# Will this change to a Trainium2 kernel pass its check?

The kernel runs 3 model parts in a row (dcn, ernie, nllbd) on the 8 cores of one Trainium2 chip. It is written with Tile and Bass and kept as a source tree under src/, which a build step joins into one file. The check builds it, runs it in the instruction-level simulator with the race detector on, and compares the outputs with a reference. The source before the change passes.

## The change

~~~diff
--- a/src/ernie/attention.py
+++ b/src/ernie/attention.py
@@ -23,10 +23,13 @@
                 st.mm(ps[:, lo:b1], st.consts.ident[:], mask[:, lo - masked:b1 - masked], False, True)
         softmax.negated_max(st, self.top, ps[:, :keys])
         softmax.exps(st, ps[:, :keys], self.probs[:, :keys], self.sum, self.top)
+        self.done = st.lanes.tau
+    def normalized(self):
+        keys = self.keys
+        self.st.nc.vector.reciprocal(out=self.inv, in_=self.sum)
+        self.st.nc.vector.tensor_scalar(out=self.probs[:, :keys], in0=self.probs[:, :keys], scalar1=self.inv, scalar2=None, op0=ALU.mult)
     def turned(self, tp, pt):
         st, nc, keys, rows = self.st, self.st.nc, self.keys, slice(self.rt * P, (self.rt + 1) * P)
-        nc.vector.reciprocal(out=self.inv, in_=self.sum)
-        nc.vector.tensor_scalar(out=self.probs[:, :keys], in0=self.probs[:, :keys], scalar1=self.inv, scalar2=None, op0=ALU.mult)
         for k in range(-(-keys // P)):
             w = min(P, keys - k * P)
             st.turn(tp[:w, k, :], self.probs[:, k * P:k * P + w])
@@ -43,17 +46,20 @@
             tile = Tile(st, ph, j, rt, count)
             tile.scores(score_tile(count))
             count += 1
-            yield None
             if before:
+                yield max(0, before.done - st.lanes.t)
                 pt = yield from finish(st, ph, before, pt, banks)
             before = tile
-    yield None
+    yield max(0, before.done - st.lanes.t)
     yield from finish(st, ph, before, pt, banks)
 def finish(st, ph, tile, pt, banks):
     nc, kvall, j = st.nc, st.t["ernie.kvall"], tile.j
     if tile.rt == 0:
         pt = st.arena.sb(f"ernie.pt{j % 2}")
     key_tiles = -(-tile.keys // P)
+    st.lanes.tau = tile.done
+    tile.normalized()
+    yield None
     tile.turned(banks.take([P, key_tiles, P], BF, "pt"), pt)
     yield 0
     if tile.rt == TILES - 1:
--- a/src/ernie/mlp.py
+++ b/src/ernie/mlp.py
@@ -2,7 +2,6 @@
 from src.common.config import ACT, ALU, BLOCK, CORES, F32, HT, P, PAIRS, QUARTER, tile_cols
 from src.ernie.config import HID, PHASES
 from src.ernie.enter import inverse_rms
-from src.ernie.oproj import send_h
 FT = 2 * HT
 def gate_up(st, j, banks, rows_banks):
     nc, sb = st.nc, st.arena.sb
@@ -12,8 +11,6 @@
     yield "w:ernie_w_up"
     yield f"hall{j}"
     rows = None
-    if 0 < j < PHASES["b"][-1]:
-        send_h(st, j + 1)
     for n in range(HID):
         ps = banks.take([P, 2, QUARTER], F32, "mlp")
         for k in range(FT):
--- a/src/ernie/oproj.py
+++ b/src/ernie/oproj.py
@@ -44,8 +44,8 @@
     by_quarter = lambda x: x.rearrange("p n (j i) -> p n j i", i=BLOCK)
     nc.vector.tensor_tensor(out=h[:].rearrange("p j n i -> p n j i"), in0=by_quarter(xm[:]), op=ALU.mult,
                             in1=ps[:].rearrange("p (j i) -> p j i", i=BLOCK).unsqueeze(1).to_broadcast([P, HT, t // BLOCK, BLOCK]))
-    send_h(st, 1)
-def send_h(st, j):
-    h = st.t["ernie.hb"][:, j - 1, :, :]
-    st.lanes.later(1500, lambda: st.ex.to_all(st.t[f"ernie.hall{j}"][:], h, f"hall{j}", repeat="R p n f -> S p R n f"))
+    yield None
+    for i, j in enumerate(PHASES["b"]):
+        st.ex.to_all(st.t[f"ernie.hall{j}"][:], h[:, i, :, :], f"hall{j}", repeat="R p n f -> S p R n f")
+        yield 2000
 
--- a/src/schedule.py
+++ b/src/schedule.py
@@ -29,7 +29,8 @@
     st.pair, st.side = st.pid // 2, st.pid % 2
     st.lanes = Lanes()
     st.nc = nc = Timed(nc, st.lanes)
-    st.lanes.patience = dict.fromkeys(("xgbp", "stbp", "kvb", "mixb0", "mixb1", "mixb2", "msbp", "hall1", "hall2", "hall3", "parts1", "parts2", "parts3"), 8000)
+    st.lanes.patience = dict.fromkeys(("xgbp", "stbp", "kvb", "mixb0", "mixb1", "mixb2", "msbp"), 8000)
+    st.lanes.patience |= dict.fromkeys(("hall1", "hall2", "hall3", "parts1", "parts2", "parts3"), 3000)
     y0 = nc.dram_tensor("y0_staged", [1024, D], BF)[:, :]
     y1 = nc.dram_tensor("y1_staged", [768, D], BF)[:, :]
     with tc.sbuf_pool(name="arena", bufs=1) as sbuf, tc.psum_pool(name="banks", bufs=1) as psum, tc.manual_schedule():
@@ -102,7 +103,7 @@
     yield from enter.enter(st, side, "b")
     yield from qkv.qkv(st, "b", ((2, 288), (3, 0), (0, 0), (1, 0), (2, 0)), [range(0, 3), range(3, 6), range(6, 8)], side)
     st.lanes.signal("qkv")
-    yield "handed"
+    yield "y.3"
     yield from qkv.keys(st, "b", side)
     yield from attention.attention(st, "b", lambda i: st.arena.ps(i % 2 * 2, [128, 1024], qkv.F32, "s"), side)
     st.lanes.signal("attended")
@@ -113,7 +114,7 @@
     st.stream.add("qkv", nllbd.LOADS)
     memory.start(st)
     st.stream.run()
-    yield "attended"
+    yield "mem"
     st.stream.add("end", nllbd.LOADS)
     st.stream.run()
 def stores(st, y0):
~~~

## Review

The change moves the softmax normalisation, replaces send_h by direct to_all sends, and alters what two lanes yield on. What does src/schedule.py do with lanes, patience and stages?

~~~text
$ cat -n src/schedule.py | sed -n '1,80p'
1	from src.common import consts, exchange, rsqrt
2	from src.common.arena import Arena, Banks
3	from src.common.config import BF, D
4	from src.common.consts import Consts, warm_up
5	from src.common.lanes import Lanes
6	from src.common.stream import Stream
7	from src.common.timed import Timed
8	from src.dcn import cross, deep, load
9	from src.dcn import out as dcn_out
10	from src.dcn import plan as dcn
11	from src.dcn.config import VECTORS as DCN_VECTORS
12	from src.ernie import attention, enter, mlp, oproj, qkv, tables
13	from src.ernie import out as ernie_out
14	from src.ernie import plan as ernie
15	from src.ernie.config import PHASES
16	from src.ernie.config import VECTORS as ERNIE_VECTORS
17	from src.nllbd import attention as nllbd_attention
18	from src.nllbd import ffn, fold, memory
19	from src.nllbd import plan as nllbd
20	from src.nllbd.config import VECTORS as NLLBD_VECTORS
21	ORDER = ["first", "start", dcn.STAGE, "qkv", "attn", "end", "last"]
22	LOADS = [*dcn.LOADS, *ernie.LOADS, *nllbd.LOADS]
23	SHARED = [*dcn.SHARED, *ernie.SHARED, *nllbd.SHARED]
24	BUFFERS = [*consts.BUFFERS, *rsqrt.BUFFERS, *dcn.BUFFERS, *ernie.BUFFERS, *nllbd.BUFFERS, *SHARED, *(load.buffer for load in LOADS)]
25	SLOTS = dcn.SLOTS + ernie.SLOTS + nllbd.SLOTS
26	def run(st):
27	    tc, nc = st.tc, st.nc
28	    st.pid = nc.partition_id()
29	    st.pair, st.side = st.pid // 2, st.pid % 2
30	    st.lanes = Lanes()
31	    st.nc = nc = Timed(nc, st.lanes)
32	    st.lanes.patience = dict.fromkeys(("xgbp", "stbp", "kvb", "mixb0", "mixb1", "mixb2", "msbp", "hall1", "hall2", "hall3", "parts1", "parts2", "parts3"), 8000)
33	    y0 = nc.dram_tensor("y0_staged", [1024, D], BF)[:, :]
34	    y1 = nc.dram_tensor("y1_staged", [768, D], BF)[:, :]
35	    with tc.sbuf_pool(name="arena", bufs=1) as sbuf, tc.psum_pool(name="banks", bufs=1) as psum, tc.manual_schedule():
36	        st.arena = Arena(tc, sbuf, psum, BUFFERS, ORDER)
37	        st.stream = Stream(st)
38	        st.consts = Consts(st)
39	        load.start(st)
40	        loads(st)
41	        shared = []
42	        for name, *_ in SHARED:
43	            st.t[name] = st.arena.sb(name)
44	            shared.append(st.t[name])
45	        nllbd.reuse(st)
46	        with exchange.open_exchange(tc, [*shared, y0, y1], SLOTS, st.lanes) as ex:
47	            st.ex = ex
48	            first(st)
49	            lanes(st, y0, y1)
50	            st.lanes.run()
51	            print("LANES", int(st.lanes.t), sorted((int(v), k) for k, v in st.lanes.events.items()))
52	def loads(st):
53	    DCN_VECTORS.load(st, st.nc.scalar)
54	    tables.start(st)
55	    ERNIE_VECTORS.load(st, st.nc.scalar)
56	    NLLBD_VECTORS.load(st, st.nc.scalar)
57	    st.stream.add("start", dcn.LOADS)
58	    st.stream.run()
59	    st.stream.add("start", ernie.LOADS)
60	    st.stream.run()
61	    ffn.start(st)
62	def first(st):
63	    warm_up(st, 7, 36)
64	    rsqrt.constants(st)
65	    nllbd_attention.start(st)
66	    load.turn(st, Banks(st.arena, (0, 1)))
67	    st.lanes.t = st.lanes.tau = 12000
68	def lanes(st, y0, y1):
69	    bank = lambda *b: Banks(st.arena, b)
70	    st.lanes.add(1, cross.lane(st, bank(0, 1), bank(6, 7)))
71	    st.lanes.add(2, deep.lane(st, bank(2, 3, 4, 5)))
72	    st.lanes.add(3, tables.lane(st, bank(6, 7)))
73	    st.lanes.add(2, dcn_out.lane(st, bank(4), y0))
74	    st.lanes.add(1, urgent(st, bank(5, 6, 7), y1))
75	    st.lanes.add(3, steady(st, bank(0, 1, 2, 3), bank(4), y1))
76	    st.lanes.add(0, later_loads(st))
77	    st.lanes.add(4, memory.lane(st, bank(4)))
78	    st.lanes.add(2, fold.lane(st, bank(4)))
79	    st.lanes.add(6, stores(st, y0))
80	    for ph, js in PHASES.items():
~~~

Lines 1 to 80 set patience by name and give steady banks 0 to 3 and 4, urgent banks 5 to 7, memory and fold bank 4. What do the remaining lines give for later_loads and the signals?

~~~text
$ cat -n src/schedule.py | sed -n '80,150p'
80	    for ph, js in PHASES.items():
81	        for j in js:
82	            st.lanes.add(5, ernie_out.lane(st, ph, j, bank(4), y1, st.outs[1]))
83	def urgent(st, banks, y1):
84	    yield "y"
85	    yield from enter.enter(st, banks, "a")
86	    yield from qkv.qkv(st, "a", ((6, 0), (6, 64), (5, 0)), [range(8)], Banks(st.arena, (7,)))
87	    yield from qkv.keys(st, "a", banks)
88	    yield from attention.attention(st, "a", lambda i: banks.take([128, 512], qkv.F32, "s"), banks)
89	    yield from oproj.oproj(st, "a", banks, banks)
90	    yield from mlp.mlp(st, "a", banks, Banks(st.arena, (4,)))
91	    st.lanes.signal("handed")
92	    small, wide = Banks(st.arena, (5,)), Banks(st.arena, (6, 7))
93	    yield from nllbd_attention.self_attention(st, small, wide)
94	    yield from ffn.project(st, wide, small, 1, "o", lambda: [st.t["nllbd.mix1"][:]], "mix1")
95	    yield from nllbd_attention.cross_attention(st, small, wide, 6)
96	    yield from ffn.project(st, wide, small, 2, "co", lambda: [st.t["nllbd.mix2"][:]], "mix2")
97	    yield from ffn.up(st, small, wide)
98	    yield from ffn.project(st, wide, small, 3, "down", lambda: [st.t["nllbd.hid"][:, k, :] for k in range(4)], "hid")
99	    yield from ffn.store(st, wide, st.outs[2])
100	def steady(st, main, side, y1):
101	    yield "shared"
102	    yield from enter.enter(st, side, "b")
103	    yield from qkv.qkv(st, "b", ((2, 288), (3, 0), (0, 0), (1, 0), (2, 0)), [range(0, 3), range(3, 6), range(6, 8)], side)
104	    st.lanes.signal("qkv")
105	    yield "handed"
106	    yield from qkv.keys(st, "b", side)
107	    yield from attention.attention(st, "b", lambda i: st.arena.ps(i % 2 * 2, [128, 1024], qkv.F32, "s"), side)
108	    st.lanes.signal("attended")
109	    yield from oproj.oproj(st, "b", main, side)
110	    yield from mlp.mlp(st, "b", main, side)
111	def later_loads(st):
112	    yield "y"
113	    st.stream.add("qkv", nllbd.LOADS)
114	    memory.start(st)
115	    st.stream.run()
116	    yield "attended"
117	    st.stream.add("end", nllbd.LOADS)
118	    st.stream.run()
119	def stores(st, y0):
120	    yield "y0"
121	    by_engine = lambda x: x.rearrange("(e r) d -> e (r d)", e=8)
122	    st.nc.sync.dma_start(out=by_engine(st.outs[0][:, :]), in_=by_engine(y0), cond=st.pid == 0)
~~~

The schedule lines showed later_loads adding the end stage of nllbd.LOADS to the stream after an event. How does arena.py place buffers and order a new tenant after the old one?

~~~text
$ cat -n src/common/arena.py | sed -n '1,80p'
1	import math
2	from concourse import mybir
3	BANKS, BANK_BYTES = 8, 2048
4	SBUF_BYTES = 212_480
5	ALIGN = 64
6	def size_of(shape, dtype):
7	    return -(-math.prod(shape[1:]) * mybir.dt.size(dtype) // ALIGN) * ALIGN
8	def pack(buffers, order):
9	    at = {stage: i for i, stage in enumerate(order)}
10	    spans = [(at[first], at[last], size_of(shape, dtype), name) for name, shape, dtype, first, last in buffers]
11	    placed, offsets = [], {}
12	    for a, b, size, name in sorted(spans, key=lambda s: (s[0] - s[1], -s[2])):
13	        place = 0
14	        for lo, hi in sorted((o, o + n) for x, y, n, o in placed if not (y < a or b < x)):
15	            if place + size <= lo:
16	                break
17	            place = max(place, hi)
18	        placed.append((a, b, size, place))
19	        offsets[name] = place
20	        assert place + size <= SBUF_BYTES, f"SBUF plan: {name} ends at {place + size}"
21	    return offsets
22	class Arena:
23	    def __init__(self, tc, sbuf, psum, buffers, order):
24	        self.tc, self.sbuf, self.psum = tc, sbuf, psum
25	        self.offsets = pack(buffers, order)
26	        self.shapes = {b[0]: (b[1], b[2]) for b in buffers}
27	        self.count = 0
28	    def sb(self, name):
29	        shape, dtype = self.shapes[name]
30	        tag = name.replace(".", "_")
31	        return self.sbuf.tile(list(shape), dtype, name=tag, tag=tag, offset=self.offsets[name])
32	    def ps(self, bank, shape, dtype, name="ps"):
33	        assert math.prod(shape[1:]) * mybir.dt.size(dtype) <= (BANKS - bank) * BANK_BYTES
34	        self.count += 1
35	        tag = f"{name}_{self.count}"
36	        return self.psum.tile(list(shape), dtype, name=tag, tag=tag, offset=bank * BANK_BYTES)
37	class Banks:
38	    def __init__(self, arena, banks):
39	        self.arena, self.banks, self.at = arena, list(banks), 0
40	    def take(self, shape, dtype, name="acc"):
41	        bank = self.banks[self.at % len(self.banks)]
42	        self.at += 1
43	        return self.arena.ps(bank, shape, dtype, name)
~~~

The diff touches normalisation order inside attention. What tiles do the scores, exps, reciprocal, scaling and turned steps use in src/ernie/attention.py, and are they double buffered?

~~~text
$ cat -n src/ernie/attention.py | sed -n '1,80p'
1	from src.common import softmax
2	from src.common.config import ALU, BF, BLOCK, F32, P, QUARTER
3	from src.ernie.config import E, HEADS, PHASES
4	ROWS = HEADS * BLOCK
5	TILES = ROWS // P
6	class Tile:
7	    def __init__(self, st, ph, j, rt, index):
8	        self.st, self.ph, self.j, self.rt = st, ph, j, rt
9	        self.keys = QUARTER * (j + 1)
10	        self.probs = st.arena.sb(f"ernie.p{index % 2}")
11	        sm = st.arena.sb(f"ernie.sm{index % 4}")
12	        self.top, self.sum, self.inv = (sm[:, i:i + 1] for i in range(3))
13	    def scores(self, ps):
14	        st, j, keys = self.st, self.j, self.keys
15	        kt, mask = st.t["ernie.kt"], st.t["ernie.mask"][:, self.rt, :, :].rearrange("p g i -> p (g i)")
16	        q = st.t[f"ernie.q{self.ph}"][:, j - PHASES[self.ph][0], :, :].rearrange("p h i -> p (h i)")[:, self.rt * P:(self.rt + 1) * P]
17	        masked = keys - QUARTER
18	        for b0 in range(0, keys, 512):
19	            b1 = min(keys, b0 + 512)
20	            lo = max(b0, masked)
21	            st.mm(ps[:, b0:b1], q, kt[:, b0:b1], True, lo >= b1)
22	            if lo < b1:
23	                st.mm(ps[:, lo:b1], st.consts.ident[:], mask[:, lo - masked:b1 - masked], False, True)
24	        softmax.negated_max(st, self.top, ps[:, :keys])
25	        softmax.exps(st, ps[:, :keys], self.probs[:, :keys], self.sum, self.top)
26	    def turned(self, tp, pt):
27	        st, nc, keys, rows = self.st, self.st.nc, self.keys, slice(self.rt * P, (self.rt + 1) * P)
28	        nc.vector.reciprocal(out=self.inv, in_=self.sum)
29	        nc.vector.tensor_scalar(out=self.probs[:, :keys], in0=self.probs[:, :keys], scalar1=self.inv, scalar2=None, op0=ALU.mult)
30	        for k in range(-(-keys // P)):
31	            w = min(P, keys - k * P)
32	            st.turn(tp[:w, k, :], self.probs[:, k * P:k * P + w])
33	        full = keys // P
34	        nc.scalar.copy(out=pt[:, :full, rows], in_=tp[:, :full, :])
35	        if keys % P:
36	            nc.scalar.copy(out=pt[:keys % P, full, rows], in_=tp[:keys % P, full, :])
37	def attention(st, ph, score_tile, banks):
38	    js = PHASES[ph]
39	    st.t[f"ernie.mix{ph}"] = st.arena.sb(f"ernie.mix{ph}")
40	    before, pt, count = None, None, 0
41	    for j in js:
42	        for rt in range(TILES):
43	            tile = Tile(st, ph, j, rt, count)
44	            tile.scores(score_tile(count))
45	            count += 1
46	            yield None
47	            if before:
48	                pt = yield from finish(st, ph, before, pt, banks)
49	            before = tile
50	    yield None
51	    yield from finish(st, ph, before, pt, banks)
52	def finish(st, ph, tile, pt, banks):
53	    nc, kvall, j = st.nc, st.t["ernie.kvall"], tile.j
54	    if tile.rt == 0:
55	        pt = st.arena.sb(f"ernie.pt{j % 2}")
56	    key_tiles = -(-tile.keys // P)
57	    tile.turned(banks.take([P, key_tiles, P], BF, "pt"), pt)
58	    yield 0
59	    if tile.rt == TILES - 1:
60	        yield None
61	        mix, at = st.t[f"ernie.mix{ph}"], j - PHASES[ph][0]
62	        out = banks.take([P, ROWS], F32, "av")
63	        for k in range(key_tiles):
64	            w = min(P, tile.keys - k * P)
65	            st.mm(out[:], kvall[:w, k, E:], pt[:w, k, :], k == 0, k == key_tiles - 1)
66	        nc.vector.tensor_copy(out=mix[:, at, :, :].rearrange("p h i -> p (h i)"), in_=out[:])
67	        send = lambda: st.ex.to_partner(st.t[f"ernie.mix{ph}p"][:, at, :, :], mix[:, at, :, :], f"mix{ph}{at}")
68	        send() if ph == "a" else st.lanes.later(2000, send)
69	        yield 0
70	    return pt
~~~

The diff alters the end of oproj.py and the sends of hall. Which tiles does oproj read and write, and which events does it await?

~~~text
$ cat -n src/ernie/oproj.py | sed -n '1,60p'
1	from src.common import colnorm
2	from src.common.config import ALU, BLOCK, F32, HT, P, tile_cols
3	from src.common.linear import linear
4	from src.ernie.config import HEADS, K_O, PHASES
5	from src.ernie.enter import gained, inverse_rms, mean_squares
6	from src.ernie.plan import tokens
7	def oproj(st, ph, banks, side):
8	    nc, sb, w = st.nc, st.arena.sb, st.t["ernie_w_o"]
9	    js, t = PHASES[ph], tokens(ph)
10	    t0 = BLOCK * js[0]
11	    own, other = st.t[f"ernie.mix{ph}"], st.t[f"ernie.mix{ph}p"]
12	    x, x2 = st.t["dcn.y"][:, :, t0:t0 + t], sb(f"ernie.x2{ph}")
13	    def evacuate(n0, ps):
14	        n = ps.shape[1]
15	        nc.vector.tensor_tensor(out=x2[:, n0:n0 + n, :], in0=ps[:], in1=x[:, n0:n0 + n, :], op=ALU.add)
16	    yield "w:ernie_w_o"
17	    yield from linear(st, banks, HT, range(K_O), lambda k, n: w[:, k, tile_cols(n, HT)],
18	                      lambda k: own[:, :, k, :] if k < HEADS else other[:, :, k - HEADS, :], t, evacuate, group=HT,
19	                      waits={HEADS: f"mix{ph}{len(js) - 1}"}, name="o")
20	    h, ms = sb(f"ernie.h{ph}"), sb(f"ernie.ms{ph}")
21	    st.t[f"ernie.x2{ph}"], st.t[f"ernie.h{ph}"] = x2, h
22	    if ph == "a":
23	        yield from in_a_hurry(st, side, x2, h, ms)
24	    else:
25	        yield from normed(st, side, x2, h, ms)
26	def in_a_hurry(st, side, x2, h, ms):
27	    gained(st, x2[:], h[:, 0, :, :], "ernie_g_m")
28	    st.ex.to_all(st.t["ernie.hall0"][:], h[:, 0, :, :], "hall0", repeat="R p n f -> S p R n f")
29	    yield None
30	    mean_squares(st, side, "a", x2, ms)
31	    st.ex.to_all(st.t["ernie.msall"][:], ms[:], "msall", repeat="R p f -> S p (R f)")
32	def normed(st, side, x2, h, ms):
33	    nc, t = st.nc, x2.shape[2]
34	    xm = st.arena.sb("ernie.xmb")
35	    gained(st, x2[:], xm[:], "ernie_g_m")
36	    yield None
37	    mean_squares(st, side, "b", x2, ms)
38	    st.ex.to_partner(st.t["ernie.msbp"][:], ms[:], "msbp")
39	    yield "msbp"
40	    rcol = inverse_rms(st, "b", ms[:], st.t["ernie.msbp"][:])
41	    yield None
42	    ps = side.take([P, t], F32, "rows")
43	    colnorm.rows(st, ps, rcol, st.arena.sb("ernie.diagb"))
44	    by_quarter = lambda x: x.rearrange("p n (j i) -> p n j i", i=BLOCK)
45	    nc.vector.tensor_tensor(out=h[:].rearrange("p j n i -> p n j i"), in0=by_quarter(xm[:]), op=ALU.mult,
46	                            in1=ps[:].rearrange("p (j i) -> p j i", i=BLOCK).unsqueeze(1).to_broadcast([P, HT, t // BLOCK, BLOCK]))
47	    send_h(st, 1)
48	def send_h(st, j):
49	    h = st.t["ernie.hb"][:, j - 1, :, :]
50	    st.lanes.later(1500, lambda: st.ex.to_all(st.t[f"ernie.hall{j}"][:], h, f"hall{j}", repeat="R p n f -> S p R n f"))
~~~

The imports of schedule.py name a plan for ernie. Which buffers and stages does src/ernie/plan.py state?

~~~text
$ cat -n src/ernie/plan.py | sed -n '1,80p'
1	from src.common.config import BF, BLOCK, CORES, F32, HALF, HT, P, QUARTER, QUARTERS, TOKENS
2	from src.common.softmax import small_buffers
3	from src.common.stream import Load
4	from src.ernie.config import E, HEADS, HID, K_O, PHASES, VECTORS
5	LOADS = [
6	    Load("ernie_w_k", 8, E, "start", "attn"),
7	    Load("ernie_w_v", 8, E, "start", "attn"),
8	    Load("ernie_w_q", 8, HEADS * E, "start", "attn"),
9	    Load("ernie_w_o", K_O, HALF, "start", "attn", tiled=True),
10	    Load("ernie_w_gate", 8, HID * P, "start", "end", halves="both"),
11	    Load("ernie_w_up", 8, HID * P, "start", "end", halves="both"),
12	    Load("ernie_w_down", HID, 2 * HALF, "start", "end", halves=""),
13	]
14	def tokens(ph):
15	    return BLOCK * len(PHASES[ph])
16	def per_phase(ph):
17	    n, t = len(PHASES[ph]), tokens(ph)
18	    return [
19	        (f"ernie.xg{ph}", (P, HT, t), BF, "qkv", "attn"),
20	        (f"ernie.st{ph}", (BLOCK, n), F32, "qkv", "attn"),
21	        (f"ernie.col{ph}", (BLOCK, 3, 4), F32, "qkv", "end"),
22	        (f"ernie.diag{ph}", (BLOCK, 4, BLOCK), F32, "qkv", "end"),
23	        (f"ernie.csr{ph}", (P, 4, t), BF, "qkv", "attn"),
24	        *((f"ernie.r{ph}{i}", (P, t * 8 if ph == "a" else 432), BF, "qkv", "attn") for i in range(3)),
25	        (f"ernie.q{ph}", (P, n, HEADS, BLOCK), BF, "qkv", "attn"),
26	        (f"ernie.k{ph}", (P, t), BF, "qkv", "attn"),
27	        (f"ernie.kv{ph}", (BLOCK, n, 2 * E), BF, "qkv", "attn"),
28	        (f"ernie.mix{ph}", (P, n, HEADS, BLOCK), BF, "attn", "end"),
29	        (f"ernie.x2{ph}", (P, HT, t), BF, "attn", "end"),
30	        (f"ernie.xm{ph}", (P, HT, t), BF, "attn", "end"),
31	        (f"ernie.ms{ph}", (BLOCK, n), F32, "attn", "end"),
32	        (f"ernie.h{ph}", (P, n, HT, BLOCK), BF, "attn", "end"),
33	        (f"ernie.y{ph}", (P, HT, t), BF, "attn", "end"),
34	    ]
35	def shared_of(ph):
36	    n, t = len(PHASES[ph]), tokens(ph)
37	    return [
38	        (f"ernie.xg{ph}p", (P, HT, t), BF, "start", "end"), (f"ernie.st{ph}p", (BLOCK, n), F32, "start", "end"),
39	        (f"ernie.mix{ph}p", (P, n, HEADS, BLOCK), BF, "start", "end"),
40	    ]
41	wide = (P, CORES, HT, BLOCK)
42	BUFFERS = [
43	    ("ernie.csn", (2 * BLOCK, 2, 2, 64), BF, "start", "dcn"),
44	    ("ernie.csx", (2 * BLOCK, 2, 2, E), BF, "start", "dcn"),
45	    ("ernie.cs", (P, 4, TOKENS), F32, "start", "attn"),
46	    ("ernie.swap", (P, P), BF, "start", "attn"),
47	    ("ernie.thr", (P, 3), F32, "start", "dcn"),
48	    ("ernie.key", (P, QUARTERS, BLOCK), F32, "start", "dcn"),
49	    ("ernie.mask", (P, 3, QUARTERS, BLOCK), BF, "start", "attn"),
50	    ("ernie.junk", (BLOCK, BLOCK), F32, "qkv", "end"),
51	    *((f"ernie.p{i}", (P, QUARTERS * 192), BF, "qkv", "attn") for i in range(2)),
52	    *((f"ernie.pt{i}", (P, 5 + i, HEADS * BLOCK), BF, "qkv", "attn") for i in range(2)),
53	    *small_buffers("ernie", 4, 1, "qkv", "attn"),
54	    *per_phase("a"), *per_phase("b"),
55	    *((f"ernie.hid{i}", (P, HID, QUARTER), BF, "attn", "end") for i in range(2)),
56	    *((f"ernie.th{i}", (P, QUARTER), BF, "attn", "end") for i in range(2)),
57	    *((f"ernie.g{i}", (P, 2, QUARTER), F32, "attn", "end") for i in range(2)),
58	    *((f"ernie.part{i}", wide, BF, "attn", "end") for i in range(2)),
59	    *((f"ernie.nat{j}", (BLOCK, HALF), BF, "end" if j else "attn", "end") for j in range(QUARTERS)),
60	    ("ernie.ra", (P, QUARTER), F32, "attn", "end"),
61	    ("ernie.kt", (P, QUARTERS * QUARTER), BF, "qkv", "attn"),
62	    ("ernie.hand", (P, HT, BLOCK // 2), BF, "attn", "end"),
63	] + VECTORS.buffers("start", "end")
64	SHARED = [
65	    ("ernie.kvall", (P, 6, 2 * E), BF, "start", "end"),
66	    *shared_of("a"), *shared_of("b"),
67	    ("ernie.msall", (BLOCK, CORES), F32, "start", "end"), ("ernie.msbp", (BLOCK, 3), F32, "start", "end"),
68	    *((f"ernie.hall{j}", wide, BF, "start", "end") for j in range(QUARTERS)),
69	    *((f"ernie.parts{j}", wide, BF, "start", "end") for j in range(QUARTERS)),
70	]
71	SLOTS = 2 * (4 + 2 + 4 + 2 + 8 + 4)
~~~

schedule.py takes nllbd.LOADS for the end stage. Which buffers do these loads fill, and at which stages do they lie?

~~~text
$ cat -n src/nllbd/plan.py | sed -n '1,80p'
1	from src.common.config import BF, BLOCK, CORES, F32, HT, P
2	from src.common.config import D as WIDTH
3	from src.common.stream import Load
4	from src.nllbd.config import COLUMNS, FT, MEM, ROWS, T, UP, VECTORS
5	LOADS = [
6	    *(Load(f"nllbd_w_{w}", FT, P, "qkv", "end", halves="both") for w in ("q", "k", "v", "ck", "cv")),
7	    Load("nllbd_w_o", 1, WIDTH, "qkv", "end", halves=""),
8	    Load("nllbd_w_cq", FT, P, "qkv", "end", halves="both"),
9	    Load("nllbd_w_co", 1, WIDTH, "qkv", "end", halves=""),
10	    Load("nllbd_w_up", FT, UP * P, "end", "end", halves="both"),
11	    Load("nllbd_w_down", UP, WIDTH, "end", "end", halves=""),
12	]
13	full = (P, FT, T)
14	ALL = ("attn", "end")
15	BUFFERS = [
16	    *((f"nllbd.memn{i}", (P, WIDTH), BF, "qkv", "end") for i in range(2)),
17	    ("nllbd.memt", (P, FT, MEM), BF, "qkv", "end"),
18	    ("nllbd.ck", (P, 2, MEM), BF, "start", "end"),
19	    ("nllbd.cv", (P, MEM // P, P), BF, *ALL),
20	    ("nllbd.mask", (T, 2, T), BF, "start", "end"),
21	    *((f"nllbd.x{i}", full, BF, *ALL) for i in range(2)),
22	    ("nllbd.xc", full, BF, *ALL),
23	    ("nllbd.junk", (T, T), F32, *ALL),
24	    ("nllbd.col", (T, 4), F32, *ALL),
25	    ("nllbd.diag", (T, 1, T), F32, *ALL),
26	    ("nllbd.rows", (P, T), F32, *ALL),
27	    ("nllbd.qk", (P, 2, T), F32, *ALL),
28	    ("nllbd.q", (P, T), BF, *ALL),
29	    ("nllbd.k", (P, 2, T), BF, "start", "end"),
30	    ("nllbd.v", (T, P), BF, *ALL),
31	    ("nllbd.sm", (T, 6), F32, *ALL),
32	    ("nllbd.p", (T, 2, MEM), BF, *ALL),
33	    ("nllbd.pt", (P, MEM // P, 2, T), BF, *ALL),
34	    *((f"nllbd.mix{i}", (P, T), BF, *ALL) for i in (1, 2)),
35	    *((f"nllbd.y{i}.own", (P, T), BF, *ALL) for i in (1, 2, 3)),
36	    *((f"nllbd.part{i}", (P, CORES, T), BF, "end" if i == 3 else "attn", "end") for i in (1, 2, 3)),
37	    ("nllbd.hidr", (P, UP, T), F32, "end", "end"),
38	    ("nllbd.hid", (P, UP, T), BF, "end", "end"),
39	    ("nllbd.brow", (P, len(ROWS)), BF, "start", "end"),
40	    ("nllbd.bown", (P, len(ROWS)), F32, "start", "end"),
41	    ("nllbd.bf", (P, VECTORS.n_cols), BF, "start", "end"),
42	    *((f"nllbd.fold_{w}", (P, UP if w == "up" else 1), F32, *ALL) for w in COLUMNS),
43	    ("nllbd.nat", (T, WIDTH), BF, "end", "end"),
44	] + VECTORS.buffers("start", "end")
45	SHARED = [("nllbd.xin", (P, CORES, HT, BLOCK // 2), BF, "start", "end")]
46	REUSED = {"nllbd.parts1": ("dcn.h1p", 0), "nllbd.y1": ("dcn.h1p", 1), "nllbd.parts2": ("dcn.x1p", 0), "nllbd.y2": ("dcn.x2p", 0),
47	          "nllbd.parts3": ("dcn.h1p", 0), "nllbd.y3": ("dcn.h2p", 0)}
48	SLOTS = 2 * 7
49	def reuse(st):
50	    n = CORES * T
51	    for name, (old, at) in REUSED.items():
52	        flat = st.t[old][:].rearrange("p n t -> p (n t)")
53	        st.t[name] = flat[:, at * n:(at + 1) * n].rearrange("p (r t) -> p r t", r=CORES)
~~~

arena.py places tiles by offset through sbuf.tile and leaves the ordering to the library. Where does the library handle manual_schedule, tile release and overlapping offsets?

~~~text
$ grep -rnE 'manual_schedule|def tile\(|overlap|released|offset: *int' docs
(library or docs, not printed)
~~~

The library page 02-tile.md speaks of offset tiles at line 48 and of manual_schedule at line 184. What does it say of waits?

~~~text
$ cat -n docs/trainium-docs/programming-models/02-tile.md | sed -n '46,72p'
(library or docs, not printed)
~~~

Page 02-tile.md says of tiles placed with offset= that the first write to a tile is held until every tile already written there, on the same bytes, has been used for the last time. Loads w_up and w_down may thus wait on tiles read after y.3. Which loads does the ffn read before y.3, and what does it await?

~~~text
$ cat -n src/nllbd/ffn.py | sed -n '1,70p'
1	from concourse import bass
2	from src.common.config import ACT, ALU, BF, CORES, F32, HALF, HT, P, tile_cols
3	from src.nllbd import norm
4	from src.nllbd.attention import norm_after
5	from src.nllbd.config import FT, ROWS, T, UP
6	def start(st):
7	    rows = st.arena.sb("nllbd.brow")
8	    first = st.pid // HT * HALF + st.pid % HT
9	    for i, w in enumerate(ROWS):
10	        st.nc.scalar.dma_start(out=rows[:, i:i + 1], in_=st.ins[f"nllbd_b_{w}"][bass.ds(first, P, step=HT)].unsqueeze(1))
11	    st.t["nllbd.brow"] = rows
12	def project(st, wide, small, i, which, xs, event):
13	    nc, w = st.nc, st.t[f"nllbd_w_{which}"]
14	    part, bias = st.arena.sb(f"nllbd.part{i}"), st.t["nllbd.bown"][:, ROWS.index(which):ROWS.index(which) + 1]
15	    yield event
16	    for c in (0, 1):
17	        ps = wide.take([P, HT, T], F32, "part")
18	        for k, x in enumerate(xs()):
19	            for n in range(HT):
20	                st.mm(ps[:, n, :], w[:, k, tile_cols(n, HT, c * HALF)], x, k == 0 and n == 0, k == w.shape[1] - 1)
21	        (nc.scalar.copy if c else nc.vector.tensor_copy)(out=part[:, c * HT:(c + 1) * HT, :], in_=ps[:])
22	    st.ex.to_all(st.t[f"nllbd.parts{i}"], part[:], f"parts.{i}", rearrange="R p S f -> S p R f")
23	    yield f"parts.{i}"
24	    ps, y = small.take([P, T], F32, "sum"), st.arena.sb(f"nllbd.y{i}.own")
25	    for r in range(CORES):
26	        st.mm(ps[:], st.consts.ident[:], st.t[f"nllbd.parts{i}"][:, r, :], r == 0, r == CORES - 1)
27	    nc.vector.tensor_scalar(out=y[:], in0=ps[:], scalar1=bias, scalar2=None, op0=ALU.add)
28	    st.ex.to_all(st.t[f"nllbd.y{i}"], y[:], f"y.{i}", repeat="R p f -> S p R f")
29	def up(st, small, wide):
30	    nc = st.nc
31	    xc = yield from norm_after(st, small, 2)
32	    yield "foldm"
33	    w = st.t["nllbd_w_up"]
34	    ps = wide.take([P, UP, T], F32, "up")
35	    dev = norm.deviation(st, small, xc)
36	    next(dev)
37	    for k in range(FT):
38	        for n in range(UP):
39	            st.mm(ps[:, n, :], w[:, k, tile_cols(n, UP)], xc[:, k, :], k == 0 and n == 0, k == FT - 1)
40	    yield None
41	    yield from dev
42	    yield None
43	    raw, hid, bias = st.arena.sb("nllbd.hidr"), st.arena.sb("nllbd.hid"), st.t["nllbd.fold_up"]
44	    nc.vector.tensor_tensor(out=raw[:], in0=ps[:], in1=st.t["nllbd.rows"][:].unsqueeze(1).to_broadcast([P, UP, T]), op=ALU.mult)
45	    for n in range(UP):
46	        if n % 2:
47	            nc.scalar.activation(out=hid[:, n, :], in_=raw[:, n, :], func=ACT.Relu, bias=bias[:, n:n + 1], scale=1.0)
48	        else:
49	            nc.vector.tensor_scalar(out=hid[:, n, :], in0=raw[:, n, :], scalar1=bias[:, n:n + 1], scalar2=0.0, op0=ALU.add, op1=ALU.max)
50	    st.t["nllbd.hid"] = hid
51	    st.lanes.signal("hid")
52	def store(st, banks, out):
53	    nc, x, nat = st.nc, st.arena.sb("nllbd.x1"), st.arena.sb("nllbd.nat")
54	    yield "y.3"
55	    nc.vector.tensor_tensor(out=x[:], in0=st.t["nllbd.x2"][:], in1=st.t["nllbd.y3"], op=ALU.add)
56	    yield None
57	    for k0 in (0, 4):
58	        ps = banks.take([T, 4 * P], BF, "y2")
59	        for k in range(4):
60	            st.turn(ps[:, k * P:(k + 1) * P], x[:, k0 + k, :])
61	        cols = slice(k0 * P, (k0 + 4) * P)
62	        (nc.scalar.copy if k0 else nc.vector.tensor_copy)(out=nat[:, cols].rearrange("p (f n) -> p n f", n=HT), in_=ps[:].rearrange("p (n f) -> p n f", n=HT))
63	        nc.sync.dma_start(out=out[:, cols], in_=nat[:, cols])
64	    yield 0
~~~

ffn.py line 28 sends y.3, so steady now waits for the down projection. arena.pack needs sizes of the buffers. What are the constants in the config files of ernie and nllbd?

~~~text
$ grep -rnE '^[A-Z_, ]+ = ' src
src/ernie/config.py:3:EPS = 1e-6
src/ernie/config.py:4:HEADS, E = 8, 128
src/ernie/config.py:5:SCALE = 0.088388348
src/ernie/config.py:6:HID = 3
src/ernie/config.py:7:K_O = 16
src/ernie/config.py:8:SHARDS = {f"ernie_w_{w}": (None, SIDE) for w in ("q", "k", "v", "o")}
src/ernie/config.py:11:VECTORS = Vectors("ernie", [("ernie_g_a", 0, HT), ("ernie_g_m", 0, HT)])
src/ernie/config.py:12:PHASES = {"a": (0,), "b": (1, 2, 3)}
src/ernie/mlp.py:6:FT = 2 * HT
src/ernie/plan.py:5:LOADS = [
src/ernie/plan.py:42:BUFFERS = [
src/ernie/plan.py:64:SHARED = [
src/ernie/plan.py:71:SLOTS = 2 * (4 + 2 + 4 + 2 + 8 + 4)
src/ernie/attention.py:4:ROWS = HEADS * BLOCK
src/ernie/attention.py:5:TILES = ROWS // P
src/nllbd/norm.py:5:FULL = [P, FT, T]
src/nllbd/config.py:3:EPS = 1e-5
src/nllbd/config.py:4:T, MEM = 96, 384
src/nllbd/config.py:5:FT = 2 * HT
src/nllbd/config.py:6:UP = 4
src/nllbd/config.py:7:E, SCALE = 64, 0.125
src/nllbd/config.py:8:COLUMNS, ROWS = ("q", "k", "v", "cq", "ck", "cv", "up"), ("o", "co", "down")
src/nllbd/config.py:9:SHARDS = {f"nllbd_w_{w}": (None, EIGHT) for w in COLUMNS} | {f"nllbd_b_{w}": (EIGHT,) for w in COLUMNS}
src/nllbd/config.py:11:VECTORS = Vectors("nllbd", [(f"nllbd_{v}_{n}", h * HALF, HT) for n in "acm" for v in "gb" for h in (0, 1)] + [("nllbd_b_up", 0, UP)]
src/nllbd/config.py:13:FOLDED = {"a": ("q", "k", "v"), "c": ("cq",), "m": ("up",)}
src/nllbd/plan.py:5:LOADS = [
src/nllbd/plan.py:14:ALL = ("attn", "end")
src/nllbd/plan.py:15:BUFFERS = [
src/nllbd/plan.py:45:SHARED = [("nllbd.xin", (P, CORES, HT, BLOCK // 2), BF, "start", "end")]
src/nllbd/plan.py:46:REUSED = {"nllbd.parts1": ("dcn.h1p", 0), "nllbd.y1": ("dcn.h1p", 1), "nllbd.parts2": ("dcn.x1p", 0), "nllbd.y2": ("dcn.x2p", 0),
src/nllbd/plan.py:48:SLOTS = 2 * 7
src/nllbd/attention.py:6:HEADS = [slice(0, E), slice(E, 2 * E)]
src/schedule.py:21:ORDER = ["first", "start", dcn.STAGE, "qkv", "attn", "end", "last"]
src/schedule.py:22:LOADS = [*dcn.LOADS, *ernie.LOADS, *nllbd.LOADS]
src/schedule.py:23:SHARED = [*dcn.SHARED, *ernie.SHARED, *nllbd.SHARED]
src/schedule.py:24:BUFFERS = [*consts.BUFFERS, *rsqrt.BUFFERS, *dcn.BUFFERS, *ernie.BUFFERS, *nllbd.BUFFERS, *SHARED, *(load.buffer for load in LOADS)]
src/schedule.py:25:SLOTS = dcn.SLOTS + ernie.SLOTS + nllbd.SLOTS
src/dcn/norm.py:5:BLOCKS = POS // P
src/dcn/config.py:3:EPS = 1e-5
src/dcn/config.py:5:SHARDS = {w: (None, SIDE) for w in ("dcn_w_c0", "dcn_w_c1", "dcn_w_c2", "dcn_w_d1", "dcn_w_d2", "dcn_w_d3")}
(91 lines in all)
~~~

The page 02-tile.md says the compile stops with a deadlock message in some overlap cases. Which library lines give the report of a cycle?

~~~text
$ grep -rnE 'Deadlock detected|deadlock.*(release|tile|order)' docs/trainium-docs/programming-models/02-tile.md
(library or docs, not printed)
~~~

Page 02-tile.md line 206 names a case in which the compile of a manual schedule stops with a deadlock: an instruction has to have a pool slot, and nothing frees that slot except an instruction written after it on its own engine. By the pack rule the 16384-byte ernie_w_q and ernie_w_o, with stages start to attn, follow the start-to-end block; nllbd_w_up and nllbd_w_down, 8192 bytes each, fill ernie_w_q, and nat, part3 and hidr, of 2048, 1536 and 1536 bytes, fall on ernie_w_o. Does the build find the resulting wait cycle?

## Verdict

1. The change makes steady wait for y.3 (schedule.py line 105) before keys, attention and oproj of phase b, and issues the end loads at mem. Softmax scaling, hall sends and patience also move.
2. Before, steady waited for handed, and the end loads for attended. The reads of ernie_w_o by oproj b (oproj.py line 17) could be written before the ffn tiles of stage end.
3. Placement: arena.pack puts ernie_w_q and ernie_w_o (16384 bytes each, start to attn) above the start-to-end buffers. Stage-end tiles reuse them: w_up and w_down take 8192 + 8192 on ernie_w_q, then nat 2048, part3 1536 and hidr 1536 lie within ernie_w_o.
4. Now ffn.up writes hidr (ffn.py line 44), then hid, and the down matmuls and part3 precede the send of y.3 (line 28). A first write waits for the last use of the earlier tile, which is oproj b on the tensor engine, written after y.3. In manual order the down matmuls stand ahead of it, and they need hid from hidr: a cycle.
5. Loads on ernie_w_q likely wait only for qkv b, written before the gate; its time against mem was not worked out.
6. Still open: the normalised probs (two p tiles, four sm tiles), where finish of a tile comes after the scores of the following tile and before the tile that takes the same p buffer, likely safe; the hall sends from distinct slices of hb, likely safe. The cycle weighs most.

Forecast: deadlock.

## The check

~~~text
tile_stack_dcn_ernie_nllbd.py: 38 modules, 1676 lines
E   concourse.bass_interp.DeadlockException: Deadlock detected!
E   Tile nllbd_hidr_7092 (needed by I-7094, InstTensorTensor from src/common/timed.py:11) is waiting for a slot of tag 'nllbd_hidr' (without tag= or offset=, a tile's tag is its name) of pool 'arena' (bufs=1); live tiles on the bytes of that tag's free slots: ernie_w_o_252.
E   If tiles on the same bytes must be live at the same time, give one of them other bytes, for example with offset= or a larger ring window.
Core 0 deadlocked waiting for tile slot nllbd_hidr_7092 (space=SB, bytes=196608, tag=Some("nllbd_hidr_arena_102")) in I-7094
(cores stuck: [0]; every core's waits and its program are in check.log)
1 failed
~~~

## Finding the cause

The build stopped at hidr waiting for ernie_w_o. Does check.log hold a LANES line for the changed kernel?

~~~text
$ grep -rnE 'LANES|deadlock|ernie_w_o|nllbd_hidr' check.log
6:Core 0, ins I-7095, InstTensorScalarPtr from src/common/timed.py:11 deadlocked waiting for instruction I-7094, InstTensorTensor from src/common/timed.py:11 to complete in instruction I-7095
7:Core 0, ins I-7096, InstActivation from src/common/timed.py:11 deadlocked waiting for instruction I-7094, InstTensorTensor from src/common/timed.py:11 to complete in instruction I-7096
8:Core 0, ins I-7097, InstTensorScalarPtr from src/common/timed.py:11 deadlocked waiting for instruction I-7094, InstTensorTensor from src/common/timed.py:11 to complete in instruction I-7097
9:Core 0, ins I-7097, InstTensorScalarPtr from src/common/timed.py:11 deadlocked waiting for instruction I-7095, InstTensorScalarPtr from src/common/timed.py:11 to start in instruction I-7097
10:Core 0, ins I-7098, InstActivation from src/common/timed.py:11 deadlocked waiting for instruction I-7094, InstTensorTensor from src/common/timed.py:11 to complete in instruction I-7098
11:Core 0, ins I-7098, InstActivation from src/common/timed.py:11 deadlocked waiting for instruction I-7096, InstActivation from src/common/timed.py:11 to start in instruction I-7098
12:Core 0, ins I-7101, InstMatmult from src/common/state.py:27 deadlocked waiting for instruction I-7095, InstTensorScalarPtr from src/common/timed.py:11 to complete in instruction I-7101
13:Core 0, ins I-7102, InstMatmult from src/common/state.py:27 deadlocked waiting for instruction I-7095, InstTensorScalarPtr from src/common/timed.py:11 to complete in instruction I-7102
14:Core 0, ins I-7102, InstMatmult from src/common/state.py:27 deadlocked waiting for instruction I-7101, InstMatmult from src/common/state.py:27 to start in instruction I-7102
15:Core 0, ins I-7103, InstMatmult from src/common/state.py:27 deadlocked waiting for instruction I-7095, InstTensorScalarPtr from src/common/timed.py:11 to complete in instruction I-7103
16:Core 0, ins I-7103, InstMatmult from src/common/state.py:27 deadlocked waiting for instruction I-7102, InstMatmult from src/common/state.py:27 to start in instruction I-7103
17:Core 0, ins I-7103, InstMatmult from src/common/state.py:27 deadlocked waiting for instruction I-7101, InstMatmult from src/common/state.py:27 to start in instruction I-7103
18:Core 0, ins I-7104, InstMatmult from src/common/state.py:27 deadlocked waiting for instruction I-7095, InstTensorScalarPtr from src/common/timed.py:11 to complete in instruction I-7104
19:Core 0, ins I-7104, InstMatmult from src/common/state.py:27 deadlocked waiting for instruction I-7103, InstMatmult from src/common/state.py:27 to start in instruction I-7104
20:Core 0, ins I-7104, InstMatmult from src/common/state.py:27 deadlocked waiting for instruction I-7101, InstMatmult from src/common/state.py:27 to start in instruction I-7104
21:Core 0, ins I-7104, InstMatmult from src/common/state.py:27 deadlocked waiting for instruction I-7102, InstMatmult from src/common/state.py:27 to start in instruction I-7104
[cut]
~~~

The build message named ernie_w_o as live under hidr. Which tiles does keys in qkv.py allocate after the y.3 gate, and which are read there from before it?

~~~text
$ cat -n src/ernie/qkv.py | sed -n '93,108p'
93	        return out
94	    st.ex.to_ranks(pieces, lambda rank: [2 * g + rank % 2 for g in range(PAIRS)], 1, arrive, f"kv{ph}")
95	def keys(st, ph, banks):
96	    yield f"kv{ph}"
97	    kvall, split = st.t["ernie.kvall"], QUARTER - P
98	    if ph == "a":
99	        st.t["ernie.kt"] = st.arena.sb("ernie.kt")
100	        parts = [(0, 0, P), (1, 0, split)]
101	    else:
102	        parts = [(1, split, P)] + [(m, 0, P) for m in range(2, 6)]
103	    first, end = (0, QUARTER) if ph == "a" else (QUARTER, 4 * QUARTER)
104	    ps = banks.take([P, end - first], BF, "kt")
105	    for m, r0, r1 in parts:
106	        c = m * P + r0 - first
107	        st.nc.tensor.transpose(ps[:, c:c + r1 - r0], kvall[r0:r1, m, :E], st.consts.ident[r0:r1, r0:r1])
108	        st.lanes.matmul(P)
~~~

The ernie.nat tiles end in stage end and may fall on the mask bytes once ernie_w_o is kept. When does out.py allocate them?

~~~text
$ cat -n src/ernie/out.py | sed -n '1,20p'
1	from src.common.config import BF, BLOCK, HALF, HT, P, QUARTER
2	from src.ernie.config import PHASES
3	def lane(st, ph, j, banks, staged, out):
4	    yield f"y{ph}{j}"
5	    i = PHASES[ph].index(j) * BLOCK
6	    y, nat = st.t[f"ernie.y{ph}"], st.arena.sb(f"ernie.nat{j}")
7	    ps = banks.take([BLOCK, HALF], BF, "y1")
8	    for n in range(HT):
9	        st.turn(ps[:, n * P:(n + 1) * P], y[:, n, i:i + BLOCK])
10	    st.nc.scalar.copy(out=nat[:].rearrange("p (f n) -> p n f", n=HT), in_=ps[:].rearrange("p (n f) -> p n f", n=HT))
11	    yield None
12	    rows = slice(QUARTER * j, QUARTER * (j + 1))
13	    def block(rank):
14	        row, cols = QUARTER * j + BLOCK * (rank // 2), slice(rank % 2 * HALF, (rank % 2 + 1) * HALF)
15	        return [(nat[:], staged[row:row + BLOCK, cols])]
16	    yield from st.ex.to_rank_0([block], staged[rows, :], 6000)
17	    st.nc.sync.dma_start(out=out[rows, :], in_=staged[rows, :], cond=st.pid == 0)
~~~

qkv.py lines 98 and 99 allocate ernie.kt in phase a, and attention.py line 21 reads it in both phases; out.py allocates ernie.nat only after its y event. The printed lines of check.log hold no LANES line. Does keeping ernie_w_o to stage end clear the wait of hidr?

The message says that nllbd.hidr waits for bytes still held by ernie_w_o. plan.py line 9 ends ernie_w_o at stage attn, so arena.pack lets the stage-end tile hidr share its bytes. The change to schedule.py that makes steady yield y.3 in place of handed puts oproj of phase b, the last reader of ernie_w_o (oproj.py line 17), behind ffn.up and the down projection in the written order. The hidr write (ffn.py line 44) waits for those tensor-engine matmuls. The check.log lines show the matmuls I-7101 onward waiting for instructions that wait for I-7094, and they stand ahead of oproj b, so none can start. The stage of ernie_w_o no longer matches its last use.

~~~diff
--- a/src/ernie/plan.py
+++ b/src/ernie/plan.py
@@ -6,7 +6,7 @@
     Load("ernie_w_k", 8, E, "start", "attn"),
     Load("ernie_w_v", 8, E, "start", "attn"),
     Load("ernie_w_q", 8, HEADS * E, "start", "attn"),
-    Load("ernie_w_o", K_O, HALF, "start", "attn", tiled=True),
+    Load("ernie_w_o", K_O, HALF, "start", "end", tiled=True),
     Load("ernie_w_gate", 8, HID * P, "start", "end", halves="both"),
     Load("ernie_w_up", 8, HID * P, "start", "end", halves="both"),
     Load("ernie_w_down", HID, 2 * HALF, "start", "end", halves=""),
~~~

The build likely clears the hidr wait. By the pack rule w_up and w_down stay on ernie_w_q, part3 and hidr move to ernie_w_k and ernie_w_v, nat to ernie.cs, and hid to ernie.pt1, whose first write comes after y.3. The check likely passes.

~~~text
tile_stack_dcn_ernie_nllbd.py: 38 modules, 1676 lines
Relative error of output 0 in the simulator: 4.344e-03
Relative error of output 1 in the simulator: 5.609e-03
Relative error of output 2 in the simulator: 7.102e-03
1 passed
~~~

## Why

With steady in src/schedule.py yielding y.3 instead of handed, oproj of phase b, which reads ernie_w_o, is written after the down projection in src/nllbd/ffn.py. nllbd.hidr lay on bytes of ernie_w_o, so its write, I-7094, waited for that later oproj. The down matmuls I-7101 to I-7104, written ahead of oproj on the tensor engine, waited for I-7095, which waited for I-7094. Ending ernie_w_o at stage end in src/ernie/plan.py, with the change kept, made the check pass. The runs do not test the gate and the earlier end loads apart. What failed was hidr on the bytes of ernie_w_o, with matmuls that needed hidr through hid written ahead of the last read of ernie_w_o; what held was other bytes for hidr or, before the change, the gates handed and attended.

Read before the verdict: src/schedule.py:1-80, src/schedule.py:80-150, src/common/arena.py:1-80, src/ernie/attention.py:1-80, src/ernie/oproj.py:1-60, src/ernie/plan.py:1-80, src/nllbd/plan.py:1-80, docs/trainium-docs/programming-models/02-tile.md:46-72, src/nllbd/ffn.py:1-70.
